# Will this change to a Trainium2 kernel pass its check?

The kernel runs 3 model parts in a row (siglip, confl, internlm) on the 8 cores of one Trainium2 chip. It is written with Tile and Bass and kept as a source tree under src/, which a build step joins into one file. The check builds it, runs it in the instruction-level simulator with the race detector on, and compares the outputs with a reference. The source before the change passes.

## The change

~~~diff
--- a/src/common/mlp.py
+++ b/src/common/mlp.py
@@ -8,6 +8,7 @@
     t.wait_ge(*loaded)
     for m, rows in enumerate(sizes):
         ps = a.f32((n + m) % 2, 256)
+        free(nc, s, (n + m) % 2)
         if n + m > 1:
             t.wait_ge(s.up_act, n + m - 1)
         for c in range(K):
@@ -18,7 +19,10 @@
         hooks.get(m, lambda: None)()
 def pieces(D):
     return [(u, lo, min(512, D - lo)) for u in range(2) for lo in range(0, D, 512)]
-def steps(nc, a, s, h, n, D, lhs, sizes, w, ready, loaded, dve=(), later=None):
+def free(nc, s, bank):
+    if bank in s.pieces:
+        nc.tensor.wait_ge(*s.pieces.pop(bank))
+def steps(nc, a, s, h, n, D, lhs, sizes, w, ready, loaded, dve=(), later=None, banks=(2, 3)):
     t, part, count = nc.tensor, a[f"part{h}"], len(pieces(D)) // 2
     def copied(q):
         mine = sum(p in dve for p in range(q))
@@ -26,12 +30,10 @@
     def step(q, u, lo, cols):
         if q == 0:
             t.wait_ge(*loaded)
-            t.wait_ge(s.dn_act, n[1])
-            t.wait_ge(s.dn_dve, n[2])
-        ps, on_dve = a.f32(2 + q % 2, cols), q in dve
-        if q > 1:
-            before = copied(q - 1)
-            t.wait_ge(*((s.dn_dve, before[1]) if q - 2 in dve else (s.dn_act, before[0])))
+        bank = banks[(n[0] + q) % len(banks)]
+        free(nc, s, bank)
+        ps, on_dve = a.f32(bank, cols), q in dve
+        s.pieces[bank] = (s.dn_dve, copied(q + 1)[1]) if on_dve else (s.dn_act, copied(q + 1)[0])
         for m, rows in enumerate(sizes):
             if q == 0 or (u == 1 and lo == 0):
                 t.wait_ge(*ready[m] if q == 0 else ready[-1])
--- a/src/common/sems.py
+++ b/src/common/sems.py
@@ -15,5 +15,6 @@
             setattr(self, n, [tc.alloc_semaphore(f"{n}{h}") for h in range(2)])
         for n in REMOTE:
             setattr(self, n, tc.alloc_semaphore(n, fresh=True))
+        self.pieces = {}
         self.gat, self.sct = (self.gat0, self.gat1), ((self.sct00, self.sct01), (self.sct10, self.sct11))
 
--- a/src/confl/attn.py
+++ b/src/confl/attn.py
@@ -19,5 +19,5 @@
     chain.collect(nc, a, s, 0, k0, 1.0, True)
 def project(nc, a, s, stream, h, outs, pieces):
     lhs = lambda m, u: a["mixT"][:, 0, h * 256 + u * 128 : h * 256 + u * 128 + 128]
-    return mlp.steps(nc, a, s, h, pieces, D, lhs, [128], a["cw_o"], [(s.at_x, outs + 2 * h + 2)], stream.at(plan.WO), (1, 3))
+    return mlp.steps(nc, a, s, h, pieces, D, lhs, [128], a["cw_o"], [(s.at_x, outs + 2 * h + 2)], stream.at(plan.WO), (1, 3), banks=(2, 3, 0, 1))
 
--- a/src/confl/conv.py
+++ b/src/confl/conv.py
@@ -56,11 +56,11 @@
         h = t // 2
         v.tensor_scalar(a["cn"][:, t, :], a.f32(CV[t], 128), tot[:, 0, t : t + 1], rs[:, t : t + 1], ALU.subtract, ALU.mult).then_inc(s.cv_dve, 1)
         nc.tensor.wait_ge(s.cv_dve, n + 1)
-        nc.tensor.transpose(a.b16(5 + h, 256)[:, (t % 2) * 128 : (t % 2) * 128 + 128], a["cn"][:, t, :], a["ident"][:, :]).then_inc(s.cv_tr, 1)
+        nc.tensor.transpose(a.b16(2 + h, 256)[:, (t % 2) * 128 : (t % 2) * 128 + 128], a["cn"][:, t, :], a["ident"][:, :]).then_inc(s.cv_tr, 1)
         if t % 2:
             nc.scalar.wait_ge(s.cv_tr, n + 1)
-            nc.scalar.activation(a["mixT"][:, 0, h * 256 : h * 256 + 256], a.b16(5 + h, 256), ACT.Silu, bias=vec("b_dw"), scale=vec("g_dw")).then_inc(s.cv_act, 1)
+            nc.scalar.activation(a["mixT"][:, 0, h * 256 : h * 256 + 256], a.b16(2 + h, 256), ACT.Silu, bias=vec("b_dw"), scale=vec("g_dw")).then_inc(s.cv_act, 1)
 def project(nc, a, s, stream, h, pieces, hooks):
     lhs = lambda m, u: a["mixT"][:, 0, h * 256 + u * 128 : h * 256 + u * 128 + 128]
-    mlp.down(mlp.steps(nc, a, s, h, pieces, D, lhs, [128], a["cw_pw2"], [(s.cv_act, 2 - h)], stream.at(plan.PW2), (1, 3)), hooks)
+    mlp.down(mlp.steps(nc, a, s, h, pieces, D, lhs, [128], a["cw_pw2"], [(s.cv_act, 2 - h)], stream.at(plan.PW2), (1, 3), banks=CV), hooks)
 
--- a/src/confl/qkv.py
+++ b/src/confl/qkv.py
@@ -1,5 +1,5 @@
 from concourse import mybir
-from src.common import tokens
+from src.common import mlp, tokens
 from src.common.exchange import ARRIVE
 from src.confl import plan
 from src.confl.config import K, SCALE
@@ -7,7 +7,7 @@
 ACT = mybir.ActivationFunctionType
 ACC, SWAP, VT = (0, 1, 4), (7, 2), 3
 ORDER = ((0, 1), (1, 0))
-def project(nc, a, s, stream, h, arrived, copies, vec, hooks={}):
+def project(nc, a, s, stream, h, arrived, vec, hooks={}):
     t, v, hall, w = nc.tensor, nc.vector, a[f"hall{h}"], a["cw_qkv"]
     cols = slice(h * 256, h * 256 + 256)
     t.wait_ge(s.gat[h], ARRIVE * arrived)
@@ -26,8 +26,8 @@
         else:
             nc.scalar.wait_ge(s.rot_pe, 6 * h + 3)
             nc.scalar.activation(a["vraw"][:, h, :], a.f32(ACC[2], 256), ACT.Identity, bias=vec("b_v")).then_inc(s.rot_act, 1)
-    t.wait_ge(s.dn_act, copies[0])
-    t.wait_ge(s.dn_dve, copies[1])
+    for b in (SWAP[1], VT):
+        mlp.free(nc, s, b)
     for i in ORDER[h]:
         t.wait_ge(s.rot_dve, 4 * h + i + 1)
         t.matmul(a.f32(SWAP[i], 256), a["swap"][:, :], (a["qraw"], a["kraw"])[i][:, cols], start=True, stop=True).then_inc(s.rot_pe, 1)
--- a/src/schedule.py
+++ b/src/schedule.py
@@ -1,6 +1,6 @@
 from concourse import mybir
 from src import prologue
-from src.common import outputs, own, plan, vectors
+from src.common import mlp, outputs, own, plan, vectors
 from src.common.arena import Arena
 from src.common.sems import Sems
 from src.common.stream import Stream
@@ -48,7 +48,7 @@
     tables.turn(nc, a, s)
     warm(nc, a, 3, 4)
     up1 = lambda h, hooks: ff.up(nc, a, s, stream, h, "f1", 10 + 4 * h, 3, C("b_f1up"), cplan.F1UP, hooks)
-    down1 = lambda h, hooks: ff.down(nc, a, s, stream, h, "f1", 10 + 4 * h, (24 + 4 * h, 16 + 4 * h, 8), cplan.F1DOWN, hooks)
+    down1 = lambda h, hooks: ff.down(nc, a, s, stream, h, "f1", 10 + 4 * h, (24 + 4 * h, 20 + 4 * h, 4), cplan.F1DOWN, hooks)
     up1(0, {2: lambda: take(1), 3: lambda: go(1, 1, 0)})
     down1(0, {0: lambda: out(1, 1)})
     nc.tensor.wait_ge(s.tab_dve, 3)
@@ -61,17 +61,17 @@
     own.seed(nc, a, s, 1, 2, 256)
     nc.tensor.wait_ge(s.kt_act, 2)
     warm(nc, a, 5, 4)
-    cqkv.project(nc, a, s, stream, 0, 4, (24, 8), C1, {0: lambda: got(1, 2, 0.5, True), 1: lambda: go(1, 2, 1)})
+    cqkv.project(nc, a, s, stream, 0, 4, C1, {0: lambda: got(1, 2, 0.5, True), 1: lambda: go(1, 2, 1)})
     out(1, 2)
     cqkv.rotate(nc, a, s, 0)
     warm(nc, a, 12, 5)
-    cqkv.project(nc, a, s, stream, 1, 4, (24, 8), C1)
+    cqkv.project(nc, a, s, stream, 1, 4, C1)
     table(nc, a, ACT.Exp, 2)
     cqkv.rotate(nc, a, s, 1)
     keep(1, 2)
     for h in range(2):
         outputs.send(nc, s, full[0], a[f"y0_{h}"][:, :], h, s.yout0)
-    attn.run(nc, a, s, stream, 8, 4, (32, 24, 8), 3)
+    attn.run(nc, a, s, stream, 8, 4, (32, 28, 4), 3)
     table(nc, a, ACT.Sigmoid, 3)
     go(0, 3, 2)
     out(0, 3)
@@ -82,8 +82,8 @@
     out(1, 3)
     key(2)
     keep(1, 3)
-    nc.tensor.wait_ge(s.dn_act, 28)
-    nc.tensor.wait_ge(s.dn_dve, 12)
+    for b in range(4):
+        mlp.free(nc, s, b)
     warm(nc, a, 5, 2)
     conv.glu(nc, a, s, stream, 0, 5, C1)
     warm(nc, a, 4, 2)
@@ -94,11 +94,12 @@
     iqkv.angles(nc, a)
     for c in (3, 4):
         keys.chunk(nc, a, s, stream, c, (2, 3))
+    for h in range(2):
+        own.seed(nc, a, s, h, 4, 256)
+    nc.tensor.wait_ge(s.kt_act, 10)
     conv.norm(nc, a, s, C1)
-    nc.tensor.wait_ge(s.kt_act, 10)
     for j, h in enumerate((1, 0)):
-        conv.project(nc, a, s, stream, h, (40 + 4 * j, 28 + 2 * j, 12 + 2 * j), {})
-        own.seed(nc, a, s, h, 4, 256)
+        conv.project(nc, a, s, stream, h, (40 + 4 * j, 32 + 2 * j, 8 + 2 * j), {})
     nc.tensor.wait_ge(s.cv_dve, 4)
     for h in (1, 0):
         got(h, 4, 1.0, True)
@@ -107,11 +108,9 @@
         for c in (5, 6) if h else ():
             key(c)
         keep(h, 4)
-    nc.tensor.wait_ge(s.dn_act, 32)
-    nc.tensor.wait_ge(s.dn_dve, 16)
     warm(nc, a, 5, 2)
     up2 = lambda j, h, hooks: ff.up(nc, a, s, stream, h, "f2", 18 + 4 * j, 6, C("b_f2up"), cplan.F2UP, hooks)
-    down2 = lambda j, h, hooks, later=None: ff.down(nc, a, s, stream, h, "f2", 18 + 4 * j, (48 + 4 * j, 32 + 4 * j, 16), cplan.F2DOWN, hooks, later)
+    down2 = lambda j, h, hooks, later=None: ff.down(nc, a, s, stream, h, "f2", 18 + 4 * j, (48 + 4 * j, 36 + 4 * j, 12), cplan.F2DOWN, hooks, later)
     for t in range(2):
         iqkv.fold(nc, a, s, stream, C(f"ilm_g{t}"), t)
     up2(0, 1, {})
--- a/src/siglip/attn.py
+++ b/src/siglip/attn.py
@@ -16,5 +16,5 @@
 def project(nc, a, s, stream, h):
     lhs = lambda m, u: a["mixT"][:, m, h * 256 + u * 128 : h * 256 + u * 128 + 128]
     ready = [(s.at_x, 2 * h + 1), (s.at_x, 2 * h + 2)]
-    return mlp.steps(nc, a, s, h, (6 * h, 2 * h, 4 * h), D, lhs, [128, 128], a["sw_o"], ready, stream.at(plan.WO), (1, 2, 4, 5))
+    return mlp.steps(nc, a, s, h, (6 * h, 4 * h, 2 * h), D, lhs, [128, 128], a["sw_o"], ready, stream.at(plan.WO), (1, 4), banks=(2, 3, 0, 1))
 
--- a/src/siglip/ff.py
+++ b/src/siglip/ff.py
@@ -11,5 +11,5 @@
     lhs = lambda m, u: a[f"hid{h}"][0 : FF[m], m, u * 128 : u * 128 + 128]
     ready = [(s.up_act, 5 * h + m + 1) for m in range(5)]
     nc.tensor.wait_ge(*stream.at(plan.DOWN_T))
-    mlp.down(mlp.steps(nc, a, s, h, (12 + 6 * h, 4 + 6 * h, 8), D, lhs, FF, a["sw_down"], ready, stream.at(plan.DOWN)), hooks)
+    mlp.down(mlp.steps(nc, a, s, h, (12 + 6 * h, 8 + 6 * h, 4), D, lhs, FF, a["sw_down"], ready, stream.at(plan.DOWN)), hooks)
 
~~~

## Review

The diff moves PSUM bank guards from fixed counts to a dictionary s.pieces, and steps now rotates over banks 2, 3 or wider lists. What does the current src/common/mlp.py do with banks, copies and semaphores in up, steps and down?

~~~text
$ cat -n src/common/mlp.py | sed -n '1,75p'
1	from concourse import mybir
2	from src.common import exchange, tokens
3	from src.common.exchange import ARRIVE
4	ACT = mybir.ActivationFunctionType
5	def up(nc, a, s, h, n, K, w, sizes, func, bias, arrived, loaded, hooks):
6	    t, hall, hid = nc.tensor, a[f"hall{h}"], a[f"hid{h}"]
7	    t.wait_ge(s.gat[h], ARRIVE * arrived)
8	    t.wait_ge(*loaded)
9	    for m, rows in enumerate(sizes):
10	        ps = a.f32((n + m) % 2, 256)
11	        if n + m > 1:
12	            t.wait_ge(s.up_act, n + m - 1)
13	        for c in range(K):
14	            i = t.matmul(ps[0:rows, :], w(c, m), tokens.half(hall, c), start=c == 0, stop=c == K - 1)
15	        i.then_inc(s.up_pe, 1)
16	        nc.scalar.wait_ge(s.up_pe, n + m + 1)
17	        nc.scalar.activation(hid[0:rows, m, :], ps[0:rows, :], func, bias=bias(m)[0:rows, 0:1]).then_inc(s.up_act, 1)
18	        hooks.get(m, lambda: None)()
19	def pieces(D):
20	    return [(u, lo, min(512, D - lo)) for u in range(2) for lo in range(0, D, 512)]
21	def steps(nc, a, s, h, n, D, lhs, sizes, w, ready, loaded, dve=(), later=None):
22	    t, part, count = nc.tensor, a[f"part{h}"], len(pieces(D)) // 2
23	    def copied(q):
24	        mine = sum(p in dve for p in range(q))
25	        return n[1] + q - mine, n[2] + mine
26	    def step(q, u, lo, cols):
27	        if q == 0:
28	            t.wait_ge(*loaded)
29	            t.wait_ge(s.dn_act, n[1])
30	            t.wait_ge(s.dn_dve, n[2])
31	        ps, on_dve = a.f32(2 + q % 2, cols), q in dve
32	        if q > 1:
33	            before = copied(q - 1)
34	            t.wait_ge(*((s.dn_dve, before[1]) if q - 2 in dve else (s.dn_act, before[0])))
35	        for m, rows in enumerate(sizes):
36	            if q == 0 or (u == 1 and lo == 0):
37	                t.wait_ge(*ready[m] if q == 0 else ready[-1])
38	            i = t.matmul(ps, lhs(m, u), w[0:rows, m, lo : lo + cols], start=m == 0, stop=m == len(sizes) - 1)
39	        i.then_inc(s.dn_pe, 1)
40	        eng = nc.vector if on_dve else nc.scalar
41	        eng.wait_ge(s.dn_pe, n[0] + q + 1)
42	        out = part[:, u, lo : lo + cols]
43	        (eng.tensor_copy(out, ps) if on_dve else eng.copy(out, ps)).then_inc(s.dn_dve if on_dve else s.dn_act, 1)
44	        if q % count == count - 1:
45	            send = lambda: scatter(nc, a, s, h, u, D, copied(q + 1))
46	            send() if later is None else later.append(send)
47	    return [lambda q=q, p=p: step(q, *p) for q, p in enumerate(pieces(D))]
48	def down(todo, hooks):
49	    for q, step in enumerate(todo):
50	        step()
51	        hooks.get(q, lambda: None)()
52	def scatter(nc, a, s, h, u, D, copies):
53	    nc.gpsimd.wait_ge(s.dn_act, copies[0])
54	    nc.gpsimd.wait_ge(s.dn_dve, copies[1])
55	    exchange.scatter(nc, s, a[f"recv{h}"][:, u : u + 1, 0:D], a[f"part{h}"][:, u : u + 1, 0:D], s.sct[h][u])
~~~

It showed that up alternates banks 0 and 1 guarded by up_act, and steps uses 2 + q % 2 with first-step waits on dn_act and dn_dve that the diff replaces by free on s.pieces. In what order does src/schedule.py issue these calls?

~~~text
$ cat -n src/schedule.py | sed -n '10,89p'
10	from src.confl import qkv as cqkv
11	from src.internlm import keys, mix, scores, spread
12	from src.internlm import qkv as iqkv
13	from src.siglip import attn as sattn
14	from src.siglip import chain as schain
15	from src.siglip import ff as sff
16	from src.siglip import start
17	ACT = mybir.ActivationFunctionType
18	BF = mybir.dt.bfloat16
19	def blocks(nc, a, s, stream, ins, pid, vs, vc, vt, full):
20	    S, C = (lambda n: a["vecS"][:, vs.col[n] :]), (lambda n: a["vecC"][:, vc.col[n] :])
21	    C1 = lambda n: C(n)[:, 0:1]
22	    key = lambda c: keys.chunk(nc, a, s, stream, c, (4, 7))
23	    got = lambda h, k, factor, seeded=False: chain.collect(nc, a, s, h, k, factor, seeded)
24	    take = lambda h: chain.handover(nc, a, s, h, 1, 288)
25	    go = lambda h, k, n: chain.settle(nc, a, s, h, k, n)
26	    out = lambda h, k: own.launch(nc, a, s, h, k, 256)
27	    keep = lambda h, k: own.save(nc, a, s, h, k, 256)
28	    sattn.run(nc, a, s, stream)
29	    table(nc, a, ACT.Gelu_apprx_tanh, 0)
30	    warm(nc, a, 5, 4)
31	    schain.settle(nc, a, s, 0)
32	    own.launch(nc, a, s, 0, 0, 288)
33	    schain.collect(nc, a, s, 1)
34	    warm(nc, a, 4, 4)
35	    schain.settle(nc, a, s, 1)
36	    own.launch(nc, a, s, 1, 0, 288)
37	    warm(nc, a, 7, 4)
38	    up_bias = a["vecS"][:, vs.col["b_up"] : vs.col["b_up"] + 4], S("b_up_t")
39	    sff.up(nc, a, s, stream, 0, up_bias, {})
40	    cplan.load_gated(nc, a, s, ins, pid)
41	    tables.loaded(nc, s, stream)
42	    tables.expand(nc, a, s, stream, a["taps"])
43	    cqkv.clear(nc, a, s)
44	    sff.down(nc, a, s, stream, 0, {})
45	    sff.up(nc, a, s, stream, 1, up_bias, {3: lambda: take(0), 4: lambda: go(0, 1, 0)})
46	    sff.down(nc, a, s, stream, 1, {1: lambda: out(0, 1)})
47	    table(nc, a, ACT.Silu, 1)
48	    tables.turn(nc, a, s)
49	    warm(nc, a, 3, 4)
50	    up1 = lambda h, hooks: ff.up(nc, a, s, stream, h, "f1", 10 + 4 * h, 3, C("b_f1up"), cplan.F1UP, hooks)
51	    down1 = lambda h, hooks: ff.down(nc, a, s, stream, h, "f1", 10 + 4 * h, (24 + 4 * h, 16 + 4 * h, 8), cplan.F1DOWN, hooks)
52	    up1(0, {2: lambda: take(1), 3: lambda: go(1, 1, 0)})
53	    down1(0, {0: lambda: out(1, 1)})
54	    nc.tensor.wait_ge(s.tab_dve, 3)
55	    key(0)
56	    nc.tensor.wait_ge(s.up_act, 14)
57	    warm(nc, a, 4, 0)
58	    up1(1, {2: lambda: got(0, 2, 0.5), 3: lambda: go(0, 2, 1)})
59	    own.launch(nc, a, s, 0, 2, 256, False)
60	    down1(1, {})
61	    own.seed(nc, a, s, 1, 2, 256)
62	    nc.tensor.wait_ge(s.kt_act, 2)
63	    warm(nc, a, 5, 4)
64	    cqkv.project(nc, a, s, stream, 0, 4, (24, 8), C1, {0: lambda: got(1, 2, 0.5, True), 1: lambda: go(1, 2, 1)})
65	    out(1, 2)
66	    cqkv.rotate(nc, a, s, 0)
67	    warm(nc, a, 12, 5)
68	    cqkv.project(nc, a, s, stream, 1, 4, (24, 8), C1)
69	    table(nc, a, ACT.Exp, 2)
70	    cqkv.rotate(nc, a, s, 1)
71	    keep(1, 2)
72	    for h in range(2):
73	        outputs.send(nc, s, full[0], a[f"y0_{h}"][:, :], h, s.yout0)
74	    attn.run(nc, a, s, stream, 8, 4, (32, 24, 8), 3)
75	    table(nc, a, ACT.Sigmoid, 3)
76	    go(0, 3, 2)
77	    out(0, 3)
78	    key(1)
79	    keep(0, 3)
80	    got(1, 3, 1.0, True)
81	    go(1, 3, 2)
82	    out(1, 3)
83	    key(2)
84	    keep(1, 3)
85	    nc.tensor.wait_ge(s.dn_act, 28)
86	    nc.tensor.wait_ge(s.dn_dve, 12)
87	    warm(nc, a, 5, 2)
88	    conv.glu(nc, a, s, stream, 0, 5, C1)
89	    warm(nc, a, 4, 2)
~~~

The order is siglip attention, ff, confl ff, qkv, attention, then conv; key(c) is keys.chunk on (4, 7), and take, go, got, own and warm sit between. The diff drops two waits near schedule lines 107 to 111 and moves own.seed before conv.norm. What do lines 88 to 150 issue?

~~~text
$ cat -n src/schedule.py | sed -n '88,150p'
88	    conv.glu(nc, a, s, stream, 0, 5, C1)
89	    warm(nc, a, 4, 2)
90	    conv.glu(nc, a, s, stream, 1, 5, C1)
91	    table(nc, a, ACT.Silu, 4)
92	    nc.tensor.wait_ge(s.kt_act, 6)
93	    conv.taps(nc, a, s)
94	    iqkv.angles(nc, a)
95	    for c in (3, 4):
96	        keys.chunk(nc, a, s, stream, c, (2, 3))
97	    conv.norm(nc, a, s, C1)
98	    nc.tensor.wait_ge(s.kt_act, 10)
99	    for j, h in enumerate((1, 0)):
100	        conv.project(nc, a, s, stream, h, (40 + 4 * j, 28 + 2 * j, 12 + 2 * j), {})
101	        own.seed(nc, a, s, h, 4, 256)
102	    nc.tensor.wait_ge(s.cv_dve, 4)
103	    for h in (1, 0):
104	        got(h, 4, 1.0, True)
105	        go(h, 4, 3)
106	        out(h, 4)
107	        for c in (5, 6) if h else ():
108	            key(c)
109	        keep(h, 4)
110	    nc.tensor.wait_ge(s.dn_act, 32)
111	    nc.tensor.wait_ge(s.dn_dve, 16)
112	    warm(nc, a, 5, 2)
113	    up2 = lambda j, h, hooks: ff.up(nc, a, s, stream, h, "f2", 18 + 4 * j, 6, C("b_f2up"), cplan.F2UP, hooks)
114	    down2 = lambda j, h, hooks, later=None: ff.down(nc, a, s, stream, h, "f2", 18 + 4 * j, (48 + 4 * j, 32 + 4 * j, 16), cplan.F2DOWN, hooks, later)
115	    for t in range(2):
116	        iqkv.fold(nc, a, s, stream, C(f"ilm_g{t}"), t)
117	    up2(0, 1, {})
118	    down2(0, 1, {})
119	    own.seed(nc, a, s, 1, 5, 256)
120	    up2(1, 0, {3: lambda: got(1, 5, 0.5, True)})
121	    def last_norm():
122	        own.average(nc, a, s, 1, 5)
123	        chain.final(nc, a, s, 1, 5)
124	        spread.square(nc, a, s)
125	    def last_spread():
126	        spread.average(nc, a, s, 13)
127	        spread.normalize(nc, a, s)
128	    rest = []
129	    down2(1, 0, {0: last_norm, 2: last_spread}, rest)
130	    spread.launch(nc, a, s)
131	    nc.gpsimd.wait_ge(s.gat[1], 112)
132	    for send in rest:
133	        send()
134	    key(7)
135	    warm(nc, a, 20, 0)
136	def tail(nc, a, s, full):
137	    outputs.send(nc, s, full[2], a["y1_1"][:, :], 0, s.yout1)
138	    table(nc, a, ACT.Exp, 5)
139	    iqkv.project(nc, a, s, 7)
140	    iqkv.rotate(nc, a, s)
141	    scores.cached(nc, a, s, lambda: (own.seed(nc, a, s, 0, 5, 256), own.total(nc, a, s, 0, 5, 256)))
142	    scores.softmax(nc, a, s, lambda: own.add(nc, a, s, 0, 5, 256, 0.5))
143	    own.rows(nc, a, s, 0, own.place(a, 0, 5, 256))
144	    nc.sync.wait_ge(s.yout0, 16 * 8)
145	    nc.sync.wait_ge(s.il_pe, 8)
146	    nc.sync.nop().then_inc(s.fin, 1)
147	    nc.scalar.wait_ge(s.yout1, 16 * 4)
148	    nc.scalar.nop().then_inc(s.fin1, 1)
149	    own.average(nc, a, s, 0, 5)
150	    chain.final(nc, a, s, 0, 5)
~~~

The diff changes norm in src/confl/conv.py to transpose into banks 2 and 3 instead of 5 and 6, and gives project the list CV as banks. The schedule shows conv.glu and keys.chunk with (2, 3) ahead. What is CV, and which banks do glu and norm write and read?

~~~text
$ cat -n src/confl/conv.py | sed -n '1,66p'
1	from concourse import mybir
2	from src.common import exchange, mlp, tokens
3	from src.common.exchange import ARRIVE
4	from src.common.rsqrt import rsqrt
5	from src.confl import plan
6	from src.confl.config import D, EPS, K, TAPS
7	ALU = mybir.AluOpType
8	ACT = mybir.ActivationFunctionType
9	AX = mybir.AxisListType
10	GLU = ((0, 1), (2, 3))
11	CV = (4, 7, 0, 1)
12	def glu(nc, a, s, stream, h, arrived, vec):
13	    t, hall, w = nc.tensor, a[f"hall{h}"], a["cw_pw1"]
14	    t.wait_ge(s.gat[h], ARRIVE * arrived)
15	    t.wait_ge(s.pw_in, 32)
16	    for i in (1, 0):
17	        for c in range(K):
18	            x = t.matmul(a.f32(GLU[h][i], 256), w[:, i, c, :], tokens.half(hall, c), start=c == 0, stop=c == K - 1)
19	        x.then_inc(s.glu_pe, 1)
20	    nc.scalar.wait_ge(s.glu_pe, 2 * h + 1)
21	    nc.scalar.activation(a["sig"][:, h, :], a.f32(GLU[h][1], 256), ACT.Sigmoid, bias=vec("b_gate")).then_inc(s.glu_act, 1)
22	    nc.vector.wait_ge(s.glu_act, h + 1)
23	    nc.vector.wait_ge(s.glu_pe, 2 * h + 2)
24	    nc.vector.scalar_tensor_tensor(a["uT"][:, 7 + 256 * h : 263 + 256 * h], a.f32(GLU[h][0], 256), vec("b_u"), a["sig"][:, h, :], ALU.add, ALU.mult).then_inc(s.glu_dve, 1)
25	def taps(nc, a, s):
26	    p, v = nc.tensor, nc.vector
27	    for t in range(4):
28	        p.wait_ge(s.glu_dve, 2 if t else 1)
29	        for j in range(TAPS):
30	            x = p.matmul(a.f32(CV[t], 128), a["uT"][:, t * 128 + j : t * 128 + j + 128], a["diag"][:, j, :], start=j == 0, stop=j == TAPS - 1)
31	        x.then_inc(s.cv_pe, 1)
32	        v.wait_ge(s.cv_pe, t + 1)
33	        v.bn_stats(a["cst"][:, t, :], a.f32(CV[t], 128))
34	        v.drain()
35	        v.bn_aggr(a["cmv"][:, t, :], a["cst"][:, t, :])
36	    mv, sq = a["cmv"], a["csq"][:, 0, :]
37	    v.drain()
38	    v.tensor_tensor(sq, mv[:, :, 0], mv[:, :, 0], ALU.mult)
39	    v.drain()
40	    v.tensor_tensor(mv[:, :, 1], mv[:, :, 1], sq, ALU.add).then_inc(s.cst_dve, 1)
41	    nc.gpsimd.wait_ge(s.cst_dve, 1)
42	    exchange.gather(nc, s, a["cstall"][:, :, :], mv[:, :, :].rearrange("p t z -> p (t z)"), s.conv)
43	def norm(nc, a, s, vec):
44	    v, tot, sq = nc.vector, a["ctot"], a["csq"][:, 0, :]
45	    v.wait_ge(s.conv, ARRIVE)
46	    v.tensor_reduce(tot[:, :, :], a["cstall"][:, :, :].rearrange("p r (t z) -> p z t r", z=2), AX.X, ALU.add)
47	    v.drain()
48	    v.tensor_scalar(tot[:, :, :], tot[:, :, :], 0.125, None, ALU.mult)
49	    v.drain()
50	    v.tensor_tensor(sq, tot[:, 0, :], tot[:, 0, :], ALU.mult)
51	    v.drain()
52	    v.scalar_tensor_tensor(tot[:, 1, :], sq, EPS, tot[:, 1, :], ALU.subtract, ALU.subtract)
53	    rs = rsqrt(v, tot[:, 1, :], a["csq"])
54	    v.drain()
55	    for n, t in enumerate((2, 3, 0, 1)):
56	        h = t // 2
57	        v.tensor_scalar(a["cn"][:, t, :], a.f32(CV[t], 128), tot[:, 0, t : t + 1], rs[:, t : t + 1], ALU.subtract, ALU.mult).then_inc(s.cv_dve, 1)
58	        nc.tensor.wait_ge(s.cv_dve, n + 1)
59	        nc.tensor.transpose(a.b16(5 + h, 256)[:, (t % 2) * 128 : (t % 2) * 128 + 128], a["cn"][:, t, :], a["ident"][:, :]).then_inc(s.cv_tr, 1)
60	        if t % 2:
61	            nc.scalar.wait_ge(s.cv_tr, n + 1)
62	            nc.scalar.activation(a["mixT"][:, 0, h * 256 : h * 256 + 256], a.b16(5 + h, 256), ACT.Silu, bias=vec("b_dw"), scale=vec("g_dw")).then_inc(s.cv_act, 1)
63	def project(nc, a, s, stream, h, pieces, hooks):
64	    lhs = lambda m, u: a["mixT"][:, 0, h * 256 + u * 128 : h * 256 + u * 128 + 128]
65	    mlp.down(mlp.steps(nc, a, s, h, pieces, D, lhs, [128], a["cw_pw2"], [(s.cv_act, 2 - h)], stream.at(plan.PW2), (1, 3)), hooks)
~~~

CV is (4, 7, 0, 1); norm's transposes share banks 2, 3 with keys.chunk, and the new conv.project leaves copies in 4, 7, 0, 1. Open hazards: key(5) on (4, 7) against those copies; norm against chunks 3, 4; attention banks 0, 1; other dn counts. Which lines of src touch PSUM through a.f32 or a.b16, and which name dn_act or dn_dve?

~~~text
$ grep -rnE 'a\.f32\(|a\.b16\(|dn_act|dn_dve|def (f32|b16|warm)' src
src/prologue.py:23:    ps = a.f32(7, vs.w)
src/prologue.py:69:    ps = a.f32(7, vs.w)
src/prologue.py:74:        ps = a.f32((2, 4)[i], vec.w)
src/schedule.py:85:    nc.tensor.wait_ge(s.dn_act, 28)
src/schedule.py:86:    nc.tensor.wait_ge(s.dn_dve, 12)
src/schedule.py:110:    nc.tensor.wait_ge(s.dn_act, 32)
src/schedule.py:111:    nc.tensor.wait_ge(s.dn_dve, 16)
src/internlm/mix.py:6:    t, ps = nc.tensor, a.f32(7, 256)
src/internlm/mix.py:26:            x = t.matmul(a.f32(bank), a["mixI"][:, g * 128 : g * 128 + 128], a["iw_o"][:, g, cols], start=g == 0, stop=g == 1)
src/internlm/mix.py:30:        (eng.tensor_copy if n % 2 else eng.copy)(part[:, cols], a.f32(bank)).then_inc(sem, 1)
src/internlm/mix.py:39:    t, ps, recv, y2 = nc.tensor, a.f32(6, 256), flat(a["recv1"]), a["y2"]
src/internlm/spread.py:14:    nc.tensor.matmul(a.f32(BANK, 1), a["gsum"][:, :], a["mv"][:, 1, 0:1], start=True, stop=True).then_inc(s.il_pe, 1)
src/internlm/spread.py:18:    v.tensor_scalar(tot[:, 1:2], a.f32(BANK, 1), -1.0 / 256, -EPS, ALU.mult, ALU.add)
src/internlm/scores.py:8:    t, ps = nc.tensor, a.f32(2, 256)
src/internlm/scores.py:22:    t.transpose(a.b16(6, B), a["vT"][:, :], a["ident"][:, :]).then_inc(s.il_pe, 1)
src/internlm/scores.py:24:    nc.scalar.copy(a["vN"][:, :], a.b16(6, B)).then_inc(s.il_act, 1)
src/internlm/scores.py:27:        x = t.transpose(a.f32(3, 256)[:, g * 128 : g * 128 + 128], a["sT"][:, g * 128 : g * 128 + 128], a["ident32"][:, :])
src/internlm/scores.py:33:    v, sc = a.f32(3, 256).rearrange("p (g s) -> p g s", g=2), nc.scalar
src/internlm/scores.py:58:    pt = a.b16(4, 256)
src/internlm/qkv.py:32:    nc.scalar.copy(a["vT"][:, :], a.f32(7, B)).then_inc(s.il_act, 1)
src/internlm/qkv.py:46:    turn(nc, a, by_group(a.f32(0, 2 * B)), by_group(a["it1"][:, :]), q).then_inc(s.il_dve, 1)
src/internlm/qkv.py:48:    turn(nc, a, a.f32(1, B), a["it2"][:, 0:B], a["rot"][:, :])
src/internlm/keys.py:8:        ps, n = a.b16(banks[i]), 2 * c + i
src/internlm/keys.py:17:        src = a.b16(banks[i]).rearrange("p (r b q) -> p b q r", r=GROUP, b=plan.KB)
src/common/warm.py:1:def warm(nc, a, n, bank):
src/common/warm.py:4:        nc.tensor.matmul(a.f32(bank), a["ident"][:, :], zeros, start=True, stop=True, skip_group_check=True)
src/common/arena.py:24:    def f32(self, i, n=512):
src/common/arena.py:26:    def b16(self, i, n=1024):
src/common/mlp.py:10:        ps = a.f32((n + m) % 2, 256)
src/common/mlp.py:29:            t.wait_ge(s.dn_act, n[1])
src/common/mlp.py:30:            t.wait_ge(s.dn_dve, n[2])
src/common/mlp.py:31:        ps, on_dve = a.f32(2 + q % 2, cols), q in dve
src/common/mlp.py:34:            t.wait_ge(*((s.dn_dve, before[1]) if q - 2 in dve else (s.dn_act, before[0])))
src/common/mlp.py:43:        (eng.tensor_copy(out, ps) if on_dve else eng.copy(out, ps)).then_inc(s.dn_dve if on_dve else s.dn_act, 1)
src/common/mlp.py:53:    nc.gpsimd.wait_ge(s.dn_act, copies[0])
src/common/mlp.py:54:    nc.gpsimd.wait_ge(s.dn_dve, copies[1])
src/common/own.py:11:    return a.f32(BANK + h, W) if k in DIRECT[h] else a["xown"][:, h, 0:W]
src/common/own.py:19:    t, ps, direct = nc.tensor, a.f32(BANK + h, W), k in DIRECT[h]
src/common/own.py:27:    t, ps, recv, sel = nc.tensor, a.f32(BANK + h, W), a[f"recv{h}"], ones(a, h, k)[0]
src/common/own.py:38:        v.scalar_tensor_tensor(x, a.f32(BANK + h, W), factor, x, ALU.mult, ALU.add)
(75 lines in all)
~~~

The visible 40 of 75 lines name keys.py lines 8 and 17, which take a.b16(banks[i]); dn waits beyond mlp.py and schedule.py are not settled by a cut list. Since key(5) and key(6) follow conv.project on banks 4 and 7, which waits does keys.chunk place before it writes a bank, and which engine reads the bank?

~~~text
$ cat -n src/internlm/keys.py | sed -n '1,40p'
1	from src.internlm import plan
2	GROUP = 8
3	def chunk(nc, a, s, stream, c, banks):
4	    t, out = nc.tensor, a["kTc"][:, plan.KB * c : plan.KB * c + plan.KB, :]
5	    raw, turned = out.rearrange("p b e -> p (b e)"), out.rearrange("p b (q r) -> p b q r", q=plan.KQ)
6	    t.wait_ge(*stream.at(plan.KEY[c]))
7	    for i in range(2):
8	        ps, n = a.b16(banks[i]), 2 * c + i
9	        if n > 1:
10	            t.wait_ge(s.kt_act, n - 1)
11	        for r in range(GROUP):
12	            lo = (GROUP * i + r) * 128
13	            x = t.transpose(ps[:, r * 128 : r * 128 + 128], raw[:, lo : lo + 128], a["ident"][:, :])
14	        x.then_inc(s.kt_pe, 1)
15	    nc.scalar.wait_ge(s.kt_pe, 2 * c + 2)
16	    for i in range(2):
17	        src = a.b16(banks[i]).rearrange("p (r b q) -> p b q r", r=GROUP, b=plan.KB)
18	        nc.scalar.copy(turned[:, :, :, GROUP * i : GROUP * i + GROUP], src).then_inc(s.kt_act, 1)
~~~

It showed that chunk 5 writes bank 4 after kt_act 9 and bank 7 after kt_act 10, with no free and no dn wait. So the copies of bank 4 by scalar and bank 7 by vector for h=0 need an order from some wait ahead of chunk 5; got, go and out at schedule lines 104 to 106 are one place to look. Which waits do own.seed and launch place, and what is BANK?

~~~text
$ cat -n src/common/own.py | sed -n '1,75p'
1	from concourse import mybir
2	from src.common import exchange
3	from src.common.exchange import ARRIVE
4	from src.common.rsqrt import rsqrt1
5	ALU = mybir.AluOpType
6	BANK = 5
7	BIAS = (0, 1, 4, 5, 6, 7)
8	DIRECT = ((3, 4), (2, 3, 4, 5))
9	HALVED = (2, 5)
10	def place(a, h, k, W):
11	    return a.f32(BANK + h, W) if k in DIRECT[h] else a["xown"][:, h, 0:W]
12	def ones(a, h, k):
13	    return (a["selh"], a["selgh"]) if k in DIRECT[h] and k in HALVED else (a["sel"], a["selg"])
14	def stat(a, h):
15	    return a.bank[BANK + h][:, 500:502]
16	def epsilon(nc, a, h, k, first):
17	    return nc.tensor.matmul(stat(a, h), a["ones1"][:, :], a["eps"][:, int(k > 0), :], start=first, stop=False, skip_group_check=True)
18	def seed(nc, a, s, h, k, W):
19	    t, ps, direct = nc.tensor, a.f32(BANK + h, W), k in DIRECT[h]
20	    t.wait_ge(s.own_dve[h], 2 * k + 2)
21	    t.wait_ge(s.own_act[h], sum(j < k for j in DIRECT[h]))
22	    if direct:
23	        t.matmul(ps, a["ident32"][:, :], a["xown"][:, h, 0:W], start=True, stop=False, skip_group_check=True)
24	    epsilon(nc, a, h, k, not direct)
25	    t.matmul(ps, ones(a, h, k)[1][:, :], a["brow"][:, BIAS[k], 0:W], start=False, stop=False, skip_group_check=True)
26	def total(nc, a, s, h, k, W):
27	    t, ps, recv, sel = nc.tensor, a.f32(BANK + h, W), a[f"recv{h}"], ones(a, h, k)[0]
28	    for u in range(2):
29	        t.wait_ge(s.sct[h][u], ARRIVE * (k + 1))
30	        for g in range(4):
31	            i = t.matmul(ps[32 * g : 32 * g + 32, :], sel[:, u, :], recv[:, u, g * W : g * W + W], start=False, stop=u == 1, skip_group_check=True)
32	    i.then_inc(s.own_pe[h], 1)
33	def add(nc, a, s, h, k, W, factor):
34	    v, x = nc.vector, a["xown"][:, h, 0:W]
35	    v.drain()
36	    v.wait_ge(s.own_pe[h], 2 * k + 2)
37	    if k not in DIRECT[h]:
38	        v.scalar_tensor_tensor(x, a.f32(BANK + h, W), factor, x, ALU.mult, ALU.add)
39	        v.drain()
40	def update(nc, a, s, h, k, W, factor=1.0):
41	    add(nc, a, s, h, k, W, factor)
42	    rows(nc, a, s, h, place(a, h, k, W))
43	def rows(nc, a, s, h, x):
44	    v, st, mv = nc.vector, a["st"][:, h, :], a["mv"][:, h, :]
45	    v.bn_stats(st, x)
46	    v.drain()
47	    v.bn_aggr(mv, st)
48	    v.drain()
49	    v.scalar_tensor_tensor(mv[:, 1:2], mv[:, 0:1], mv[:, 0:1], mv[:, 1:2], ALU.mult, ALU.add).then_inc(s.own_dve[h], 1)
50	def average(nc, a, s, h, k):
51	    nc.tensor.wait_ge(s.own_dve[h], 2 * k + 3)
52	    nc.tensor.matmul(stat(a, h), a["gsum"][:, :], a["mv"][:, h, :], start=False, stop=True, skip_group_check=True).then_inc(s.own_pe[h], 1)
53	def moments(nc, a, s, h, k):
54	    v, ps, tot = nc.vector, stat(a, h), a["tot"][:, h, :]
55	    v.wait_ge(s.own_pe[h], 2 * k + 3)
56	    v.tensor_scalar(tot[:, 2:3], ps[:, 0:1], ps[:, 0:1], ps[:, 1:2], ALU.mult, ALU.subtract)
57	    return ps[:, 0:1], rsqrt1(v, tot[:, 2:3], a["nw"][:, h, :])
58	def normalize(nc, a, s, h, k, W, gain, bias):
59	    v, xn, tmp = nc.vector, a[f"xn{h}"][:, 0:W], a[f"tmp{h}"][:, 0:W]
60	    mean, r = moments(nc, a, s, h, k)
61	    v.scalar_tensor_tensor(tmp, place(a, h, k, W), mean, gain, ALU.subtract, ALU.mult)
62	    v.drain()
63	    v.scalar_tensor_tensor(xn, tmp, r, bias, ALU.mult, ALU.add)
64	    turn(nc, a, s, h, W)
65	def turn(nc, a, s, h, W):
66	    v, xn, K = nc.vector, a[f"xn{h}"][:, 0:W], W // 32
67	    v.drain()
68	    v.transpose(a[f"hsend{h}"][:, 0:W].rearrange("p (c t) -> p c t", c=K), xn.rearrange("p (q c) -> p c q", c=K)).then_inc(s.own_dve[h], 1)
69	def save(nc, a, s, h, k, W):
70	    nc.scalar.wait_ge(s.own_dve[h], 2 * k + 4)
71	    nc.scalar.copy(a["xown"][:, h, 0:W], place(a, h, k, W)).then_inc(s.own_act[h], 1)
72	def launch(nc, a, s, h, k, W, hold=True):
73	    nc.gpsimd.wait_ge(s.own_dve[h], 2 * k + 4)
74	    exchange.gather(nc, s, a[f"hall{h}"][:, :, 0:W], a[f"hsend{h}"][:, 0:W], s.gat[h])
75	    if hold:
~~~

BANK is 5; seed and total touch 5 + h, total waits sct[h], and average waits own_dve[h] behind vector work, likely ordering bank 7. Scalar's first copy of h=0 into dn_act stays open for bank 4. Where are collect and settle of the chain modules, and what does collect do?

~~~text
$ grep -rnE 'def (collect|settle|handover|final)|own\.(total|update|average|normalize|seed|add|rows|turn|moments|save)\(|(own_dve|own_act|own_pe)\[|def at\(|KEY *=|KEY\[|def scatter|def gather' src
src/schedule.py:27:    keep = lambda h, k: own.save(nc, a, s, h, k, 256)
src/schedule.py:61:    own.seed(nc, a, s, 1, 2, 256)
src/schedule.py:101:        own.seed(nc, a, s, h, 4, 256)
src/schedule.py:119:    own.seed(nc, a, s, 1, 5, 256)
src/schedule.py:122:        own.average(nc, a, s, 1, 5)
src/schedule.py:141:    scores.cached(nc, a, s, lambda: (own.seed(nc, a, s, 0, 5, 256), own.total(nc, a, s, 0, 5, 256)))
src/schedule.py:142:    scores.softmax(nc, a, s, lambda: own.add(nc, a, s, 0, 5, 256, 0.5))
src/schedule.py:143:    own.rows(nc, a, s, 0, own.place(a, 0, 5, 256))
src/schedule.py:149:    own.average(nc, a, s, 0, 5)
src/internlm/mix.py:38:def collect(nc, a, s):
src/internlm/spread.py:13:    nc.tensor.wait_ge(s.own_dve[1], own_done)
src/internlm/plan.py:1:KEY = range(40, 48)
src/internlm/plan.py:14:        stream.load(nc.sync, KEY[c], a["kTc"][:, KB * c : KB * c + KB, :].rearrange("p b e -> p (b e)"), src[c, :, :])
src/internlm/keys.py:6:    t.wait_ge(*stream.at(plan.KEY[c]))
src/common/stream.py:5:    def at(self, key):
src/common/mlp.py:52:def scatter(nc, a, s, h, u, D, copies):
src/common/own.py:20:    t.wait_ge(s.own_dve[h], 2 * k + 2)
src/common/own.py:21:    t.wait_ge(s.own_act[h], sum(j < k for j in DIRECT[h]))
src/common/own.py:32:    i.then_inc(s.own_pe[h], 1)
src/common/own.py:36:    v.wait_ge(s.own_pe[h], 2 * k + 2)
src/common/own.py:49:    v.scalar_tensor_tensor(mv[:, 1:2], mv[:, 0:1], mv[:, 0:1], mv[:, 1:2], ALU.mult, ALU.add).then_inc(s.own_dve[h], 1)
src/common/own.py:51:    nc.tensor.wait_ge(s.own_dve[h], 2 * k + 3)
src/common/own.py:52:    nc.tensor.matmul(stat(a, h), a["gsum"][:, :], a["mv"][:, h, :], start=False, stop=True, skip_group_check=True).then_inc(s.own_pe[h], 1)
src/common/own.py:55:    v.wait_ge(s.own_pe[h], 2 * k + 3)
src/common/own.py:68:    v.transpose(a[f"hsend{h}"][:, 0:W].rearrange("p (c t) -> p c t", c=K), xn.rearrange("p (q c) -> p c q", c=K)).then_inc(s.own_dve[h], 1)
src/common/own.py:70:    nc.scalar.wait_ge(s.own_dve[h], 2 * k + 4)
src/common/own.py:71:    nc.scalar.copy(a["xown"][:, h, 0:W], place(a, h, k, W)).then_inc(s.own_act[h], 1)
src/common/own.py:73:    nc.gpsimd.wait_ge(s.own_dve[h], 2 * k + 4)
src/common/exchange.py:2:def gather(nc, s, out, src, sem):
src/common/exchange.py:4:def scatter(nc, s, out, src, sem):
src/confl/chain.py:4:def collect(nc, a, s, h, k, factor, seeded=False):
src/confl/chain.py:5:    seeded or own.seed(nc, a, s, h, k, W)
src/confl/chain.py:6:    own.total(nc, a, s, h, k, W)
src/confl/chain.py:7:    own.update(nc, a, s, h, k, W, factor)
src/confl/chain.py:8:def handover(nc, a, s, h, k, Ws):
src/confl/chain.py:10:    own.seed(nc, a, s, h, k, Ws)
src/confl/chain.py:11:    own.total(nc, a, s, h, k, Ws)
src/confl/chain.py:13:    v.wait_ge(s.own_pe[h], 2 * k + 2)
src/confl/chain.py:22:    own.rows(nc, a, s, h, x[:, 0:W])
src/confl/chain.py:25:def settle(nc, a, s, h, k, n):
(58 lines in all)
~~~

The grep pointed to src/confl/chain.py: collect at line 4 calls own.total and own.update, and settle starts at line 25; keys load on nc.sync in src/internlm/plan.py line 14. Does settle, which go runs between conv.project and key(5), contain a scalar step or a dn_act wait that reaches the tensor engine?

~~~text
$ cat -n src/confl/chain.py | sed -n '1,50p'
1	from src.common import own
2	from src.confl.config import W
3	MOVES = ((0, 0, 256, 0, 0), (1, 0, 32, 0, 256), (1, 32, 224, 1, 0), (2, 0, 64, 1, 224), (2, 64, 192, 2, 0), (3, 0, 96, 2, 192), (3, 96, 160, 3, 0))
4	def collect(nc, a, s, h, k, factor, seeded=False):
5	    seeded or own.seed(nc, a, s, h, k, W)
6	    own.total(nc, a, s, h, k, W)
7	    own.update(nc, a, s, h, k, W, factor)
8	def handover(nc, a, s, h, k, Ws):
9	    v, t, x, y, ps = nc.vector, nc.tensor, a["xown"][:, h, :], a[f"y0_{h}"], a.f32(own.BANK + h, Ws)
10	    own.seed(nc, a, s, h, k, Ws)
11	    own.total(nc, a, s, h, k, Ws)
12	    v.drain()
13	    v.wait_ge(s.own_pe[h], 2 * k + 2)
14	    v.tensor_tensor(y[:, :], ps, x[:, 0:Ws], own.ALU.add).then_inc(s.y_dve, 1)
15	    t.wait_ge(s.y_dve, h + 1)
16	    for g, lo, n, src, first in MOVES:
17	        t.matmul(ps[32 * g : 32 * g + 32, lo : lo + n], a["ident"][:, 32 * src : 32 * src + 32], y[:, first : first + n], start=True, stop=True, skip_group_check=True)
18	    own.epsilon(nc, a, h, k, False).then_inc(s.hand_pe, 1)
19	    v.wait_ge(s.hand_pe, h + 1)
20	    v.tensor_copy(x[:, 0:W], ps[:, 0:W])
21	    v.drain()
22	    own.rows(nc, a, s, h, x[:, 0:W])
23	def norm(a, n):
24	    return a["normL"][:, 2 * n, :], a["normL"][:, 2 * n + 1, :]
25	def settle(nc, a, s, h, k, n):
26	    own.average(nc, a, s, h, k)
27	    own.normalize(nc, a, s, h, k, W, *norm(a, n))
28	def final(nc, a, s, h, k):
29	    v, x, tmp, (gain, bias) = nc.vector, own.place(a, h, k, W), a[f"tmp{h}"][:, 0:W], norm(a, 4)
30	    mean, r = own.moments(nc, a, s, h, k)
31	    v.scalar_tensor_tensor(tmp, x, mean, gain, own.ALU.subtract, own.ALU.mult)
32	    v.drain()
33	    v.scalar_tensor_tensor(a[f"y1_{h}"][:, :], tmp, r, bias, own.ALU.mult, own.ALU.add).then_inc(s.y_dve, 1)
~~~

Settle holds average on the tensor engine and normalize on vector, no scalar step and no dn wait, so bank 7 is ordered by own_dve[1] while bank 4 is not so far. Is there any other dn_act or dn_dve wait in src, or a sync wait ahead of the key loads, that could carry the scalar copy to chunk 5?

~~~text
$ grep -rnE 'dn_act|dn_dve|sync\.wait_ge|KEY|s\.pieces|queue\.wait|eng\.wait_ge|q\.wait_ge' src
src/prologue.py:35:    nc.sync.wait_ge(s.gat[1], ARRIVE)
src/prologue.py:40:    wait = lambda sem, n: nc.sync.wait_ge(sem, ARRIVE * n)
src/prologue.py:41:    nc.sync.wait_ge(s.vec_pe, 4)
src/prologue.py:78:        eng.wait_ge(s.vec_dve, 3)
src/schedule.py:85:    nc.tensor.wait_ge(s.dn_act, 28)
src/schedule.py:86:    nc.tensor.wait_ge(s.dn_dve, 12)
src/schedule.py:110:    nc.tensor.wait_ge(s.dn_act, 32)
src/schedule.py:111:    nc.tensor.wait_ge(s.dn_dve, 16)
src/schedule.py:144:    nc.sync.wait_ge(s.yout0, 16 * 8)
src/schedule.py:145:    nc.sync.wait_ge(s.il_pe, 8)
src/internlm/mix.py:29:        eng.wait_ge(s.il_pe, 11 + n)
src/internlm/plan.py:1:KEY = range(40, 48)
src/internlm/plan.py:14:        stream.load(nc.sync, KEY[c], a["kTc"][:, KB * c : KB * c + KB, :].rearrange("p b e -> p (b e)"), src[c, :, :])
src/internlm/keys.py:6:    t.wait_ge(*stream.at(plan.KEY[c]))
src/common/stream.py:12:            eng.wait_ge(self.ring[i % RING], 16 * (i // RING))
src/common/mlp.py:29:            t.wait_ge(s.dn_act, n[1])
src/common/mlp.py:30:            t.wait_ge(s.dn_dve, n[2])
src/common/mlp.py:34:            t.wait_ge(*((s.dn_dve, before[1]) if q - 2 in dve else (s.dn_act, before[0])))
src/common/mlp.py:41:        eng.wait_ge(s.dn_pe, n[0] + q + 1)
src/common/mlp.py:43:        (eng.tensor_copy(out, ps) if on_dve else eng.copy(out, ps)).then_inc(s.dn_dve if on_dve else s.dn_act, 1)
src/common/mlp.py:53:    nc.gpsimd.wait_ge(s.dn_act, copies[0])
src/common/mlp.py:54:    nc.gpsimd.wait_ge(s.dn_dve, copies[1])
src/common/attention.py:29:        eng.wait_ge(s.at_p, n + i)
src/common/attention.py:31:        eng.wait_ge(s.at_r, n + i + 1)
src/common/attention.py:33:        eng.wait_ge(s.at_t, n + i - 2)
src/common/sems.py:1:LOCAL = """zero up_pe up_act dn_pe dn_act dn_dve at_s at_m at_e at_r at_p at_t
src/confl/plan.py:42:    nc.sync.wait_ge(s.row_in, 160)
src/confl/qkv.py:29:    t.wait_ge(s.dn_act, copies[0])
src/confl/qkv.py:30:    t.wait_ge(s.dn_dve, copies[1])
src/siglip/plan.py:28:    nc.sync.wait_ge(s.zero, 1)
src/siglip/qkv.py:51:        eng.wait_ge(s.zero, 2)
src/siglip/qkv.py:66:    eng.wait_ge(s.gat[h], ARRIVE)
src/siglip/qkv.py:79:        eng.wait_ge(s.v_pe, u + 1)
~~~

No other src line names dn_act or dn_dve in a way that carries the scalar copy to chunk 5; confl qkv lines 29 and 30 are replaced by free. The sync queue does wait in src/prologue.py at lines 35 to 41. Could one of those waits hold key 5 until the h=0 copies were done?

~~~text
$ cat -n src/prologue.py | sed -n '26,66p'
26	    nc.vector.tensor_copy(a["biasA"][:, :], ps[:, 0:9])
27	    nc.vector.tensor_copy(a["gainA"][:, :], ps[:, 9:18]).then_inc(s.col_dve, 1)
28	    return pid
29	def small(nc, a, s, stream, ins, rows):
30	    splan.load_rows(nc, a, stream, ins)
31	    cplan.load_rows(nc, a, stream, ins)
32	    cplan.norm_rows(nc, s, ins, rows)
33	    splan.load_norm(nc, a, s, ins)
34	def weights(nc, a, s, stream, ins, rows):
35	    nc.sync.wait_ge(s.gat[1], ARRIVE)
36	    splan.load_rest(nc, a, s, stream, ins)
37	    cplan.load(nc, a, stream, ins)
38	    cplan.norms(nc, a, s, rows)
39	def later(nc, a, s, stream, ins):
40	    wait = lambda sem, n: nc.sync.wait_ge(sem, ARRIVE * n)
41	    nc.sync.wait_ge(s.vec_pe, 4)
42	    wait(s.gat[1], 2)
43	    iplan.keys(nc, a, stream, ins, range(1))
44	    wait(s.sct[0][1], 2)
45	    iplan.keys(nc, a, stream, ins, range(1, 4))
46	    wait(s.sct[1][1], 2)
47	    iplan.values(nc, a, stream, ins, 0, 2)
48	    wait(s.sct[0][1], 3)
49	    iplan.keys(nc, a, stream, ins, range(4, 6))
50	    wait(s.sct[1][1], 3)
51	    iplan.values(nc, a, stream, ins, 2, 3)
52	    iplan.keys(nc, a, stream, ins, range(6, 7))
53	    wait(s.gat[1], 4)
54	    iplan.values(nc, a, stream, ins, 4, 6)
55	    cplan.load_last(nc, a, stream, ins, cplan.F2UP)
56	    wait(s.sct[1][1], 4)
57	    cplan.load_last(nc, a, stream, ins, cplan.F2DOWN)
58	    wait(s.gat[1], 5)
59	    iplan.weights(nc, a, stream, ins, range(1))
60	    iplan.keys(nc, a, stream, ins, range(7, 8))
61	    wait(s.conv, 1)
62	    iplan.weights(nc, a, stream, ins, range(1, 3))
63	    wait(s.sct[1][1], 5)
64	    iplan.last(nc, a, stream, ins)
65	    wait(s.sct[1][1], 6)
66	    iplan.values(nc, a, stream, ins, 3, 4)
~~~

Key 5 loads at line 49 behind sct[0][1] at 3, ahead of the conv.project round, so it does not carry the scalar copy; bank 4 stays unordered. Attention banks 0 and 1 remain open. In src/confl/attn.py, which the diff changes, where do project's steps stand against the attention work of either half?

~~~text
$ cat -n src/confl/attn.py | sed -n '1,24p'
1	from src.common import attention, mlp, own
2	from src.confl import chain, plan
3	from src.confl.config import D, DH, W
4	def run(nc, a, s, stream, n, outs, pieces, k0):
5	    nc.tensor.wait_ge(s.rot_dve, 7)
6	    nc.tensor.wait_ge(s.rot_act, 4)
7	    rows = lambda hd: slice(64 * hd, 64 * hd + 64)
8	    q = lambda hd, t: a["qT"][:, hd, t * 128 : t * 128 + 128]
9	    k = lambda hd: a["kT"][:, 0, :]
10	    v = lambda c, hd: a["V"][:, c, hd * DH : hd * DH + DH]
11	    mix = lambda hd, h: a["mixT"][rows(hd), 0, h * 256 : h * 256 + 256]
12	    out = lambda h: project(nc, a, s, stream, h, outs, tuple(x + 2 * h * y for x, y in zip(pieces, (2, 1, 1))))
13	    half0 = out(0)
14	    rest = lambda: nc.tensor.wait_ge(s.rot_dve, 8)
15	    attention.run(nc, a, s, n, q, k, v, mix, lambda hd: 0.0, DH, 64, 5, {0: [rest], 8: half0[0:2], 9: half0[2:4]})
16	    mlp.down(out(1), {})
17	    for h in range(2):
18	        own.seed(nc, a, s, h, k0, W)
19	    chain.collect(nc, a, s, 0, k0, 1.0, True)
20	def project(nc, a, s, stream, h, outs, pieces):
21	    lhs = lambda m, u: a["mixT"][:, 0, h * 256 + u * 128 : h * 256 + u * 128 + 128]
22	    return mlp.steps(nc, a, s, h, pieces, D, lhs, [128], a["cw_o"], [(s.at_x, outs + 2 * h + 2)], stream.at(plan.WO), (1, 3))
~~~

In src/confl/attn.py half 0's steps run as attention hooks 8 and 9 and half 1 follows, so those lines place the work but do not show attention's own banks; banks 0 and 1 stay open there. The firm gap is bank 4 at key(5). Does the check report two unordered accesses there?

## Verdict

1. The diff moves conv.project's copies from banks 2 and 3 to CV = (4, 7, 0, 1) and drops the tensor waits on dn_act 32 and dn_dve 16. On the tensor engine, dn_act and dn_dve are now waited on only through free; gpsimd still waits on both in scatter.
2. For key(5), keys.py lines 8 to 13 write the bank after kt_act and the key load, without free. Key(5) uses banks 4 and 7 (schedule lines 22, 108) after both projections.
3. The second projection, h=0, has n = (44, 34, 10). Its step 0 is copied from bank 4 by scalar to dn_act 35; its step 1 from bank 7 by vector to dn_dve 11. Its own frees wait for the first projection's copies, at most dn_act 34 and dn_dve 10.
4. Bank 7 is closed: average waits own_dve[1] at 11, raised by vector after that copy (own.py 49, 51).
5. Bank 4 is not: total waits sct[1], which needs h=1's copies; settle has no scalar step; kt_act 9 is older; key 5 loads after sct[0][1] at 3 (prologue 48, 49). Thus the transposes of chunk 5 may overwrite bank 4 while scalar reads it.
6. Closed: norm on banks 2 and 3 follows kt_act 10, moved ahead; seeds in 5 and 6 no longer meet norm; project follows cv_dve 4 on the tensor engine.
7. Open: attention's own use of banks 0 and 1 in both models. Step 5 weighs most: likely a race.

Forecast: data race.

## The check

~~~text
tile_stack_siglip_confl_internlm.py: 41 modules, 1517 lines
E   concourse.bass_interp.WorkerRaceCondition: Worker process crashed during simulation: 1 (exit code 1), 2 (exit code 1), 3 (exit code 1), 4 (exit code 1), 5 (exit code 1), 6 (exit code 1), 7 (exit code 1), 8 (exit code 1)
E   Worker 1 raised bass_rust.PsumBankConflict: PSUM bank conflict (core 0): PE WRITE(bank4) and the earlier Activation READ(bank4) both use PSUM bank 4, partitions 0-31, and nothing orders them: the earlier instruction is Activation instruction #154 and engine PE is only synchronized with Activation instructions through #153. Two engines may not access one 2048-byte PSUM bank within the same 32-partition quadrant at the same time, reads included and whether or not their bytes overlap (here partitions 0-127 on Activation and 0-127 on PE): the bank is one single-ported RAM per partition and the hardware does not arbitrate. On trn2 the NEFF runs to completion and NRT reports TRAINIUM_NC_ERROR_TYPE_PSUM_COLLISION (NRT_EXEC_COMPLETED_WITH_ERR, code 1004), a colliding read can return corrupted data and a colliding Activation or DVE write is mostly dropped; measured for every pairing of a PE write, an Activation read or write and a DVE read or write in one block, clean across quadrants and across banks. Order the two with a semaphore wait, or put them on different banks. (neuron-cc's sched
E   Prior Instruction I-2693 : ACT TensorCopy wait:S[dn_pe]>=45 out=[dt.bfloat16@timed_kernel/part0_132_set:[[2304, 128], [1, 512]]] in=[dt.float32@bank4_set:[[512, 128], [1, 512]]]  update:S[dn_act]++1 layer=timed_kernel
E   Current Instruction I-2753 :  PE Matmult wait:S[kt_act]>=9 out=[dt.bfloat16@bank4_set:[[1024, 128], [1, 128]]] in=[dt.bfloat16@timed_kernel/ident_94_set:[[128, 128], [1, 128]], dt.bfloat16@timed_kernel/kTc_203_set+10240:[[16384, 128], [1, 128]]] start_tensor_calc=True stop_tensor_calc=True is_transpose=True tile_size=(128, 128) tile_position=(0, 0)  layer=timed_kernel
E   Prior READ AP: PhysicalAccessPattern(ap=[[512, 128], [1, 512]], offset=0, dtype=dt.float32, dynamic_ap_info=None, memref='bank4', memsetref='bank4_set', shape_register=None, bass_ap=None)
E   Current WRITE AP: PhysicalAccessPattern(ap=[[1024, 128], [1, 128]], offset=0, dtype=dt.bfloat16, dynamic_ap_info=None, memref='bank4', memsetref='bank4_set', shape_register=None, bass_ap=None)
E   Prior Instruction Traceback:
E     File "test_sim_stack_siglip_confl_internlm.py", line 1161, in test_tile_stack_siglip_confl_internlm
E       _rtest()
E     File "test_sim_stack_siglip_confl_internlm.py", line 867, in test_tile_stack_siglip_confl_internlm
E       _ret = tile_stack_siglip_confl_internlm_kernel(tc, ins, outs)
E     File "src/main.py:6, in tile_stack_siglip_confl_internlm_kernel
E       schedule__run(tc, ins, outs)
E     File "src/schedule.py:168, in schedule__run
E       schedule__blocks(nc, a, s, stream, ins, pid, vs, vc, vt, full)
E     File "src/schedule.py:102, in schedule__blocks
E       confl_conv__project(nc, a, s, stream, h, (40 + 4 * j, 32 + 2 * j, 8 + 2 * j), {})
E     File "src/confl/conv.py:65, in confl_conv__project
E       common_mlp__down(common_mlp__steps(nc, a, s, h, pieces, confl_config__D, lhs, [128], a["cw_pw2"], [(s.cv_act, 2 - h)], stream.at(confl_plan__PW2), (1, 3), banks=confl_conv__CV), hooks)
E     File "src/common/mlp.py:52, in common_mlp__down
E       step()
E     File "src/common/mlp.py:49, in <lambda>
E       return [lambda q=q, p=p: step(q, *p) for q, p in enumerate(common_mlp__pieces(D))]
E     File "src/common/mlp.py:45, in step
E       (eng.tensor_copy(out, ps) if on_dve else eng.copy(out, ps)).then_inc(s.dn_dve if on_dve else s.dn_act, 1)
E   Current Instruction Traceback:
E     File "test_sim_stack_siglip_confl_internlm.py", line 1161, in test_tile_stack_siglip_confl_internlm
E       _rtest()
E     File "test_sim_stack_siglip_confl_internlm.py", line 867, in test_tile_stack_siglip_confl_internlm
E       _ret = tile_stack_siglip_confl_internlm_kernel(tc, ins, outs)
E     File "src/main.py:6, in tile_stack_siglip_confl_internlm_kernel
E       schedule__run(tc, ins, outs)
E     File "src/schedule.py:168, in schedule__run
E       schedule__blocks(nc, a, s, stream, ins, pid, vs, vc, vt, full)
E     File "src/schedule.py:109, in schedule__blocks
E       key(c)
E     File "src/schedule.py:22, in <lambda>
E       key = lambda c: internlm_keys__chunk(nc, a, s, stream, c, (4, 7))
E     File "src/internlm/keys.py:13, in internlm_keys__chunk
E       x = t.transpose(ps[:, r * 128 : r * 128 + 128], raw[:, lo : lo + 128], a["ident"][:, :])
E   (The other workers' errors are in this exception's `raised`, and on stderr.)
1 failed
~~~

## Finding the cause

The check reports the bank 4 conflict: scalar's copy behind dn_pe 45 against chunk 5's transpose behind kt_act 9. After the second conv.project, banks 0 and 1 still hold copies too, and iqkv.fold runs ahead of up2 at schedule lines 113 to 116. Which banks do fold and the later functions of src/internlm/qkv.py write?

~~~text
$ cat -n src/internlm/qkv.py | sed -n '1,60p'
1	from concourse import mybir
2	from src.common import tokens
3	from src.common.exchange import ARRIVE
4	from src.internlm import plan
5	from src.internlm.config import B, K
6	ALU = mybir.AluOpType
7	OUT = ((0, 0), (0, B), (1, 0), (7, 0))
8	HALF = (slice(0, 64), slice(64, 128))
9	def fold(nc, a, s, stream, gains, t):
10	    v = nc.vector
11	    for i in range(3):
12	        v.wait_ge(*stream.at(plan.W[2 * i + t]))
13	    t and v.drain()
14	    for c in range(K):
15	        w, g = a["iw_qkv"][:, c, :], gains[:, c : c + 1]
16	        if t:
17	            x = v.scalar_tensor_tensor(w, a["iw_qkv"][:, K + c, :], g, w, ALU.mult, ALU.add)
18	        else:
19	            x = v.tensor_scalar(w, w, g, None, ALU.mult)
20	    x.then_inc(s.il_fold, 1)
21	def project(nc, a, s, arrived):
22	    t = nc.tensor
23	    t.wait_ge(s.il_fold, 2)
24	    t.wait_ge(s.kt_act, 16)
25	    t.wait_ge(s.gat[1], ARRIVE * arrived)
26	    for m, (bank, lo) in enumerate(OUT):
27	        for c in range(K):
28	            w = a["iw_qkv"][:, c, m * B : m * B + B]
29	            x = t.matmul(a.bank[bank][:, lo : lo + B], w, tokens.tile(a["hall1"], c, 1), start=c == 0, stop=c == K - 1)
30	        m and x.then_inc(s.il_pe, 1)
31	    nc.scalar.wait_ge(s.il_pe, 4)
32	    nc.scalar.copy(a["vT"][:, :], a.f32(7, B)).then_inc(s.il_act, 1)
33	def angles(nc, a):
34	    nc.vector.tensor_scalar(a["taps"][HALF[1], 16:17], a["taps"][HALF[1], 16:17], -1.0, None, ALU.mult)
35	def turn(nc, a, ps, tmp, out):
36	    v, cos, sin = nc.vector, a["taps"][:, 15:16], a["taps"][:, 16:17]
37	    for z in range(2):
38	        v.tensor_scalar(tmp[HALF[z], :], ps[HALF[1 - z], :], sin[HALF[1 - z], :], None, ALU.mult)
39	    v.drain()
40	    return v.scalar_tensor_tensor(out, ps, cos, tmp, ALU.mult, ALU.add)
41	def rotate(nc, a, s):
42	    v = nc.vector
43	    q = a["qI"][:, :, :].rearrange("p b g -> p g b")
44	    by_group = lambda t: t.rearrange("p (g b) -> p g b", g=2)
45	    v.wait_ge(s.il_pe, 2)
46	    turn(nc, a, by_group(a.f32(0, 2 * B)), by_group(a["it1"][:, :]), q).then_inc(s.il_dve, 1)
47	    v.wait_ge(s.il_pe, 3)
48	    turn(nc, a, a.f32(1, B), a["it2"][:, 0:B], a["rot"][:, :])
49	    v.drain()
50	    k = a["rot"][:, :].unsqueeze(1).broadcast_to([128, 2, B])
51	    v.tensor_tensor(by_group(a["prod"][:, :]), q, k, ALU.mult).then_inc(s.il_dve, 1)
~~~

Neither fold nor angles writes a bank: they write a["iw_qkv"] and a["taps"]. Other code may write a bank with an entry left in s.pieces, which the visible part of the earlier list did not settle. Which lines under src/common and beyond name a PSUM bank by warm, bank index or free in the changed tree?

~~~text
$ grep -rnE 'free\(nc|s\.pieces|self\.pieces|a\.bank\[|BANK *=|BANKS|banks|warm\(nc' src
src/schedule.py:30:    warm(nc, a, 5, 4)
src/schedule.py:34:    warm(nc, a, 4, 4)
src/schedule.py:37:    warm(nc, a, 7, 4)
src/schedule.py:49:    warm(nc, a, 3, 4)
src/schedule.py:57:    warm(nc, a, 4, 0)
src/schedule.py:63:    warm(nc, a, 5, 4)
src/schedule.py:67:    warm(nc, a, 12, 5)
src/schedule.py:86:        mlp.free(nc, s, b)
src/schedule.py:87:    warm(nc, a, 5, 2)
src/schedule.py:89:    warm(nc, a, 4, 2)
src/schedule.py:111:    warm(nc, a, 5, 2)
src/schedule.py:134:    warm(nc, a, 20, 0)
src/internlm/spread.py:6:BANK = 6
src/internlm/scores.py:31:    return a.bank[1][:, 256:258]
src/internlm/qkv.py:29:            x = t.matmul(a.bank[bank][:, lo : lo + B], w, tokens.tile(a["hall1"], c, 1), start=c == 0, stop=c == K - 1)
src/internlm/keys.py:3:def chunk(nc, a, s, stream, c, banks):
src/internlm/keys.py:8:        ps, n = a.b16(banks[i]), 2 * c + i
src/internlm/keys.py:17:        src = a.b16(banks[i]).rearrange("p (r b q) -> p b q r", r=GROUP, b=plan.KB)
src/common/warm.py:1:def warm(nc, a, n, bank):
src/common/arena.py:5:BANKS = 8
src/common/arena.py:12:        self.bank = [nc.alloc_psum_tensor(f"bank{i}", [128, 512], F32) for i in range(BANKS)]
src/common/arena.py:19:    def listed(self, names, banks, without=()):
src/common/arena.py:21:        return [self.t[n][(slice(None),) * len(self.t[n].shape)] for n in names] + [self.bank[b][:, :] for b in banks]
src/common/mlp.py:11:        free(nc, s, (n + m) % 2)
src/common/mlp.py:22:def free(nc, s, bank):
src/common/mlp.py:23:    if bank in s.pieces:
src/common/mlp.py:24:        nc.tensor.wait_ge(*s.pieces.pop(bank))
src/common/mlp.py:25:def steps(nc, a, s, h, n, D, lhs, sizes, w, ready, loaded, dve=(), later=None, banks=(2, 3)):
src/common/mlp.py:33:        bank = banks[(n[0] + q) % len(banks)]
src/common/mlp.py:34:        free(nc, s, bank)
src/common/mlp.py:36:        s.pieces[bank] = (s.dn_dve, copied(q + 1)[1]) if on_dve else (s.dn_act, copied(q + 1)[0])
src/common/own.py:6:BANK = 5
src/common/own.py:15:    return a.bank[BANK + h][:, 500:502]
src/common/attention.py:50:    return a.bank[PV[i // 4][i % 2]][lo : lo + dh, col : col + 256]
src/common/attention.py:68:    warm(nc, a, idle, PV[0][0])
src/common/sems.py:18:        self.pieces = {}
src/confl/attn.py:22:    return mlp.steps(nc, a, s, h, pieces, D, lhs, [128], a["cw_o"], [(s.at_x, outs + 2 * h + 2)], stream.at(plan.WO), (1, 3), banks=(2, 3, 0, 1))
src/confl/conv.py:65:    mlp.down(mlp.steps(nc, a, s, h, pieces, D, lhs, [128], a["cw_pw2"], [(s.cv_act, 2 - h)], stream.at(plan.PW2), (1, 3), banks=CV), hooks)
src/confl/qkv.py:30:        mlp.free(nc, s, b)
src/siglip/start.py:22:    warm(nc, a, 4, 2)
(44 lines in all)
~~~

Fold runs on vector and waits on loads, and iqkv.project in the tail uses banks 0, 1 and 7 after kt_act 16; up frees 0 and 1 at mlp line 11. The listed free callers lack keys.chunk, the next writer of banks 4 and 7. Does a free there cure the conflict and let the rest of the run pass?

The message names scalar's copy from bank 4 into part0 (dn_pe 45, the first step of conv.project for h=0) and the tensor transpose of key(5) into bank 4, which waits on kt_act 9. The change gave conv.project banks=CV, so bank 4 holds a piece until dn_act 35 and bank 7 one until dn_dve 11. Both waits stand in s.pieces, but keys.chunk line 8 takes its banks without mlp.free. The tensor engine had waited on dn_act through 34 at most, set by the frees of the first projection's pieces. Before the change the pieces lay in banks 2 and 3, which key(5) does not touch. The line that set it off is conv.py line 65.

~~~diff
--- a/src/internlm/keys.py
+++ b/src/internlm/keys.py
@@ -1,3 +1,4 @@
+from src.common import mlp
 from src.internlm import plan
 GROUP = 8
 def chunk(nc, a, s, stream, c, banks):
@@ -6,6 +7,7 @@
     t.wait_ge(*stream.at(plan.KEY[c]))
     for i in range(2):
         ps, n = a.b16(banks[i]), 2 * c + i
+        mlp.free(nc, s, banks[i])
         if n > 1:
             t.wait_ge(s.kt_act, n - 1)
         for r in range(GROUP):
~~~

The check likely passes: chunk 5 waits for dn_act 35 before it writes bank 4 and for dn_dve 11 before bank 7. Chunks that meet no entry in s.pieces gain no wait, and each wait concerns a copy whose matmul is already ahead on the tensor engine, so no deadlock is likely.

~~~text
tile_stack_siglip_confl_internlm.py: 41 modules, 1519 lines
Relative error of output 0 in the simulator: 3.650e-03
Relative error of output 1 in the simulator: 4.978e-03
Relative error of output 2 in the simulator: 6.475e-03
1 passed
~~~

The fix was run again with one part left out at a time (lines of the changed kernel):
- src/internlm/keys.py:1: needed; without it: E   NameError: name 'mlp' is not defined
- src/internlm/keys.py:9: needed; without it: E   concourse.bass_interp.WorkerRaceCondition: Worker process crashed during simulation: 1 (exit code 1), 2 (exit code 1), 3 (exit code 1), 4 (exit code 1), 5 (exit code 1), 6 (exit code 1), 7 (exit c

## Why

conv.project (src/confl/conv.py line 65) now puts its pieces in CV, banks 4, 7, 0 and 1, and the tensor engine's waits for their copies are left to mlp.free. keys.chunk, which key(5) calls on banks 4 and 7, did not call it. For h=0 scalar's copy out of bank 4 raises dn_act to 35, while chunk 5's transpose waited on kt_act 9; the check failed with PsumBankConflict on that pair. With mlp.free in src/internlm/keys.py it passed, and without that call WorkerRaceCondition came back. The runs do not isolate bank 7.

In these runs key(5) failed where bank 4 held a piece whose scalar copy the tensor engine had not waited for, and held where bank 4 carried no such piece or free waited for the copy first.

Read before the verdict: src/common/mlp.py:1-75, src/schedule.py:10-89, src/schedule.py:88-150, src/confl/conv.py:1-66, src/internlm/keys.py:1-40, src/common/own.py:1-75, src/confl/chain.py:1-50, src/prologue.py:26-66, src/confl/attn.py:1-24.
